# Will this change to a Trainium2 kernel pass its check?

The kernel runs 3 model parts in a row (aimv2, helium, llama1b) on the 8 cores of one Trainium2 chip. It is written with Tile and Bass and kept as a source tree under src/, which a build step joins into one file. The check builds it, runs it in the instruction-level simulator with the race detector on, and compares the outputs with a reference. The source before the change passes.

## The change

~~~diff
--- a/src/aimv2/attend.py
+++ b/src/aimv2/attend.py
@@ -1,3 +1,4 @@
+from src.aimv2 import config
 from src.common import consts, evac, pe, softmax
 def scores(nc, A, L, R, i):
     for part in (("a_kT", 0), ("a_kT", 1), ("a_qT", i // 2)):
@@ -30,6 +31,7 @@
     out = A.f32(bank)[:, (i % 2) * 128:(i % 2) * 128 + 128]
     return L.pe.up(pe.group(nc, out, ((A["a_v"][:, j, :], A["a_pT"][:, j, tok]) for j in range(4))))
 def hand_over(nc, A, L, R, h, bank, at):
-    out = A["a_mixT"][:, :].rearrange("p (s i t) -> p i s t", s=8, i=4)[:, 2 * h:2 * h + 2, :, :]
-    evac.leave(nc, A, L, R, "dve", bank, at, out, A.f32(bank)[:, 0:256].rearrange("p (i s t) -> p i s t", i=2, s=8))
+    for c in range(2):
+        out = A["a_mixT"][:, :].rearrange("p (s j t) -> p j s t", s=8, j=4)[:, config.BLOCKS.index(2 * h + c), :, :]
+        evac.leave(nc, A, L, R, "dve", bank, at, out, A.f32(bank)[:, c * 128:c * 128 + 128].rearrange("p (s t) -> p s t", s=8))
 
--- a/src/aimv2/close.py
+++ b/src/aimv2/close.py
@@ -17,9 +17,9 @@
     n = output.factor(nc, A, L, R, A[f"a_sq{h}"], A[f"a_rs{h}"][:, :], at, 1024, config.NEXT_EPS)
     L.act.hold(nc.vector, n)
     L.dve.hold(nc.vector, L.dve.n)
-    t, w = 16 - 16 * h, 16 + 16 * h
-    L.dve.up(nc.vector.tensor_tensor(out=A[f"a_u{h}"][:, :, :], in0=A[f"a_y{h}"][:, :, t:t + w],
-                                     in1=A[f"a_rs{h}"][:, t:t + w].unsqueeze(1).to_broadcast((128, 8, w)), op=ALU.mult))
+    w = 32 - 16 * h
+    L.dve.up(nc.vector.tensor_tensor(out=A[f"a_u{h}"][:, :, :], in0=A[f"a_y{h}"][:, :, 0:w],
+                                     in1=A[f"a_rs{h}"][:, 0:w].unsqueeze(1).to_broadcast((128, 8, w)), op=ALU.mult))
     L.dve.last(A[f"a_u{h}"])
 def rows(nc, A, L, R, h):
     n = {}
--- a/src/aimv2/config.py
+++ b/src/aimv2/config.py
@@ -2,6 +2,7 @@
 EPS = 1e-5
 NEXT_EPS = 1e-6
 SCALE = 0.088388348
+BLOCKS = (1, 2, 3, 0)
 F_CHUNKS = ((0, 128), (128, 128), (256, 96))
 TENSORS = [
     ("a_x", (128, 4, 1024), BF), ("a_xr", (64, 1024), BF), ("a_g2", (128, 2, 8), BF), ("a_g", (128, 2, 8), F32),
@@ -19,7 +20,7 @@
         (f"a_hm{_h}", (128, 8, 32), BF), (f"a_hmT{_h}", (128, 8, 8, 32), BF),
         (f"a_sil{_h}", (128, 3, 256), BF), (f"a_hid{_h}", (128, 3, 256), BF),
         (f"a_y{_h}", (128, 8, 32), BF), (f"a_sq{_h}", (128, 8, 32), BF), (f"a_rs{_h}", (128, 32), F32),
-        (f"a_u{_h}", (128, 8, 16 + 16 * _h), BF), (f"a_uT{_h}", (128, 8, 8, 16 + 16 * _h), BF), (f"a_rows{_h}", (32, 2, 1024), BF),
+        (f"a_u{_h}", (128, 8, 32 - 16 * _h), BF), (f"a_uT{_h}", (128, 8, 8, 32 - 16 * _h), BF), (f"a_rows{_h}", (32, 2, 1024), BF),
     ]
     for _p in range(2):
         TENSORS += [(f"a_yp{_h}{_p}", (128, 8, 4, 32), BF), (f"a_rp{_h}{_p}", (128, 8, 4, 32), BF)]
--- a/src/aimv2/loads.py
+++ b/src/aimv2/loads.py
@@ -1,4 +1,5 @@
 from concourse import bass
+from src.aimv2 import config
 from src.common import consts
 def interleaved(w):
     return w[:, :].rearrange("(p k) m -> p k m", k=8)
@@ -16,8 +17,8 @@
            part=A["a_wo"][:, 4 * g:4 * g + 4, :], key=("a_wo", g))
 def second(nc, A, W, ins, pid):
     x = ins["aimv2_x"]
-    for i in range(4):
-        W.load("a_xr", x[bass.ds(pid * 16 + 128 * i, 16), :], part=A["a_xr"][i * 16:(i + 1) * 16, :], key=("a_xr", i))
+    for j, block in enumerate(config.BLOCKS):
+        W.load("a_xr", x[bass.ds(pid * 16 + 128 * block, 16), :], part=A["a_xr"][j * 16:(j + 1) * 16, :], key=("a_xr", j))
 def third(nc, A, W, ins, table):
     W.load("a_wg", interleaved(ins["aimv2_w_gate"]))
     W.load("a_wu", interleaved(ins["aimv2_w_up"]))
--- a/src/aimv2/stages.py
+++ b/src/aimv2/stages.py
@@ -99,15 +99,12 @@
     with K.section(f"aimv2_rows{h}") as (nc, A, L, W, R):
         closing.rows(nc, A, L, R, h)
         L.ends(A, pe=f"a_y{h} consts")
-    if h == 0:
-        K.X.move(K.A["h_x20"][:, 0, :], K.A["a_rows0"][16:32, :, :].rearrange("t c n -> t (c n)"), rearrange="R t (S n) -> S (R t) n",
-                 sizes=dict(S=8))
-    else:
-        K.X.move(K.A["h_x21"][:, :, :], K.A["a_rows1"][:, :, :].rearrange("t c n -> t (c n)"),
-                 rearrange="R (i t) (S n) -> S (R t) i n", sizes=dict(i=2, t=16, S=8))
+    blocks = 2 - h
+    K.X.move(K.A[f"h_x2{h}"][:, :, :], K.A[f"a_rows{h}"][0:16 * blocks, :, :].rearrange("t c n -> t (c n)"),
+             rearrange="R (i t) (S n) -> S (R t) i n", sizes=dict(i=blocks, t=16, S=8))
 def result(K, h):
-    y0, rows = K.A["a_y0A"], K.A[f"a_rows{h}"]
+    y0, rows, blocks = K.A["a_y0A"], K.A[f"a_rows{h}"], config.BLOCKS[2 * h:2 * h + 2]
     def pairs(r):
-        return [(y0[16 * r:16 * r + 16, 2 * h + i, :], rows[16 * i:16 * i + 16, 0, :]) for i in range(2)]
-    K.X.to_first(y0[:, 2 * h:2 * h + 2, :], pairs)
+        return [(y0[16 * r:16 * r + 16, block, :], rows[16 * j:16 * j + 16, 0, :]) for j, block in enumerate(blocks)]
+    K.X.to_first([y0[:, block, :] for block in blocks], pairs)
 
--- a/src/common/exchange.py
+++ b/src/common/exchange.py
@@ -34,7 +34,7 @@
                 self.handle.remote_dma(dst, src, remote_sem=arrived, local_sem=read, pid=to.peer_pid,
                                        routing_id=to.peer_routing_id, dma_engine_mask=to.peer_dma_mask)
             if rank == 0:
-                self.handle.wait_inc(arrived, total, acquire=[out])
+                self.handle.wait_inc(arrived, total, acquire=out)
         sent.append(pairs)
     def close(self):
         self.settle("last")
--- a/src/common/layout.py
+++ b/src/common/layout.py
@@ -6,7 +6,7 @@
     (("a_wo",), ("l_KT", "l_wo")),
     (("h_wq", "h_wk", "h_wv"),
      ("h_qb", "h_t2", "h_qr", "h_p0", "h_p1", "h_p2", "l_wk", "l_pT", "l_dg", "l_vx", "l_M", "l_kn", "l_a", "l_b")),
-    (("l_K",), ("h_pT1", "h_pT2", "l_p")),
-    (("a_wg", "a_wu", "a_wd"), ("l_V20", "l_V21", "l_yp", "l_qk", "l_v"), ("l_y2",)),
+    (("l_K",), ("h_pT2", "l_p", "l_y2")),
+    (("a_wg", "a_wu", "a_wd"), ("l_V20", "l_V21", "l_yp", "l_qk", "l_v", "h_pT1", "h_y10", "h_y11", "h_y12")),
 )
 
--- a/src/helium/config.py
+++ b/src/helium/config.py
@@ -6,7 +6,7 @@
     ("h_fq", (128, 8, 256), BF), ("h_fk", (128, 8, 128), BF), ("h_fv", (128, 8, 128), BF),
     ("h_cs", (128, 2, 3, 64), BF), ("h_cs2", (128, 2, 3, 64, 2), BF), ("h_csT", (128, 2, 384), BF),
     ("h_qb", (128, 4, 384), BF), ("h_t2", (128, 3, 384), BF), ("h_qr", (128, 3, 384), BF),
-    ("h_v", (128, 3, 128), BF), ("h_x20", (128, 1, 256), BF), ("h_x21", (128, 2, 256), BF),
+    ("h_v", (128, 3, 128), BF), ("h_x20", (128, 2, 256), BF), ("h_x21", (128, 1, 256), BF),
     ("h_scout", (128, 2, 16), BF), ("h_scoutA", (128, 8, 2, 16), BF), ("h_x3", (128, 2, 16), BF), ("h_x3A", (128, 8, 2, 16), BF),
 ]
 for _i in range(3):
--- a/src/helium/output.py
+++ b/src/helium/output.py
@@ -11,11 +11,11 @@
     L.dve.last(A["h_x3"])
     L.pe.last(A["h_wo"], A["h_scoutA"], A["h_x20"], A["consts"])
 def block(nc, A, L, R, i):
-    bank, x2 = R.take(nc.tensor), A["h_x21" if i else "h_x20"]
+    bank, x2 = R.take(nc.tensor), A[f"h_x2{i // 2}"]
     out = A.f32(bank)[:, 0:256]
     n = L.pe.up(pe.group(nc, out, ((A[f"h_mixA{i}"][:, j // 2, j % 2, :], A["h_wo"][:, j, :]) for j in range(16))))
     L.pe.hold(nc.vector, n)
-    L.dve.up(nc.vector.tensor_tensor(out=A[f"h_y1{i}"][:, :], in0=out, in1=x2[:, max(i - 1, 0), :], op=ALU.add))
+    L.dve.up(nc.vector.tensor_tensor(out=A[f"h_y1{i}"][:, :], in0=out, in1=x2[:, i % 2, :], op=ALU.add))
     R.free(bank, L.dve)
     L.dve.last(A[f"h_y1{i}"], x2)
     L.pe.last(A["h_wo"], A[f"h_mixA{i}"])
--- a/src/helium/qkv.py
+++ b/src/helium/qkv.py
@@ -1,20 +1,14 @@
 from src.common import consts, evac, pe
 HEADS = (("h_fk", 0), ("h_fq", 0), ("h_fq", 128), ("h_fv", 0))
-def pair(nc, A, L, R, part, first, on):
-    w, u = 128 * (1 + part), A[f"a_uT{part}"]
+def pair(nc, A, L, R, i, first, on):
+    u, t, tok = A[f"a_uT{i // 2}"], 16 * (i % 2), slice(i * 128, (i + 1) * 128)
     bank = R.take(nc.tensor)
+    psum = A.f32(bank)[:, 0:256].rearrange("p (c t) -> p c t", c=2)
     for c in range(2):
         name, at = HEADS[first + c]
-        out = A.f32(bank)[:, c * w:(c + 1) * w].rearrange("p (r t) -> p r t", r=8)
-        last = pe.group(nc, out, ((A[name][:, k, at:at + 128], u[:, :, k, :]) for k in range(8)))
-    n = L.pe.up(last)
-    for c in range(2):
-        dst = A["h_qb"][:, first + c, 128 * part:128 * part + w]
-        src = A.f32(bank)[:, c * w:(c + 1) * w]
-        evac.leave(nc, A, L, R, on, bank, n, dst.rearrange("p (i r t) -> p r i t", r=8, t=16),
-                   src.rearrange("p (r i t) -> p r i t", r=8, t=16))
-def values(nc, A, L, R, part):
-    blocks = (0,) if part == 0 else (1, 2)
-    evac.turned(nc, A, L, R, "act", [A["h_qb"][:, 3, i * 128:(i + 1) * 128] for i in blocks], consts.get(A, "ident"),
-                128, 128, A["h_v"][:, blocks[0]:blocks[-1] + 1, :], "p (i e) -> p i e", e=128)
+        last = pe.group(nc, psum[:, c, :].rearrange("p (r t) -> p r t", r=8),
+                        ((A[name][:, k, at:at + 128], u[:, :, k, t:t + 16]) for k in range(8)))
+    evac.leave(nc, A, L, R, on, bank, L.pe.up(last), A["h_qb"][:, first:first + 2, tok], psum)
+def values(nc, A, L, R, i):
+    evac.turned(nc, A, L, R, "act", [A["h_qb"][:, 3, i * 128:(i + 1) * 128]], consts.get(A, "ident"), 128, 128, A["h_v"][:, i, :])
 
--- a/src/helium/rope.py
+++ b/src/helium/rope.py
@@ -1,22 +1,17 @@
 from concourse import mybir
 from src.common import consts
 ALU = mybir.AluOpType
-def turn(nc, A, L, R, part):
-    w = 128 * (1 + part)
-    tok = slice(128 * part, 128 * part + w)
+def turn(nc, A, L, R, i):
+    tok = slice(i * 128, (i + 1) * 128)
     qb, t2, qr = (A[n][:, 0:3, tok] for n in ("h_qb", "h_t2", "h_qr"))
-    cos, sin = A["h_csT"][:, 0, tok], A["h_csT"][:, 1, tok]
-    groups = ((0, 3),) if part == 0 else ((0, 2), (2, 3))
-    banks = []
-    for a, b in groups:
-        bank = R.take(nc.tensor)
-        out = A.f32(bank)[:, 0:(b - a) * w].rearrange("p (h t) -> p h t", h=b - a)
-        banks.append((a, b, out, bank, L.pe.up(nc.tensor.matmul(out, consts.get(A, "swap"), qb[:, a:b, :], start=True, stop=True))))
-    L.dve.up(nc.vector.tensor_tensor(out=qr, in0=qb, in1=cos.unsqueeze(1).to_broadcast((128, 3, w)), op=ALU.mult))
-    for a, b, out, bank, n in banks:
-        L.pe.hold(nc.vector, n)
-        n = L.dve.up(nc.vector.tensor_tensor(out=t2[:, a:b, :], in0=out, in1=sin.unsqueeze(1).to_broadcast((128, b - a, w)), op=ALU.mult))
-        R.free(bank, L.dve)
+    cos, sin = (A["h_csT"][:, c, tok].unsqueeze(1).to_broadcast((128, 3, 128)) for c in range(2))
+    bank = R.take(nc.tensor)
+    psum = A.f32(bank)[:, 0:384].rearrange("p (h t) -> p h t", h=3)
+    n = L.pe.up(nc.tensor.matmul(psum, consts.get(A, "swap"), qb, start=True, stop=True))
+    L.dve.up(nc.vector.tensor_tensor(out=qr, in0=qb, in1=cos, op=ALU.mult))
+    L.pe.hold(nc.vector, n)
+    n = L.dve.up(nc.vector.tensor_tensor(out=t2, in0=psum, in1=sin, op=ALU.mult))
+    R.free(bank, L.dve)
     L.dve.hold(nc.vector, n)
     L.dve.up(nc.vector.tensor_tensor(out=qr, in0=qr, in1=t2, op=ALU.add))
 
--- a/src/helium/stages.py
+++ b/src/helium/stages.py
@@ -1,15 +1,15 @@
 from src.helium import attend as attention
 from src.helium import output as projection
 from src.helium import qkv, rope
-def project(K, p):
-    with K.section(f"helium_qkv{p}") as (nc, A, L, W, R):
+def project(K, i):
+    with K.section(f"helium_qkv{i}") as (nc, A, L, W, R):
         for first in (0, 2):
-            qkv.pair(nc, A, L, R, p, first, "dve" if first else "act")
-        L.ends(A, pe=f"a_uT{p} h_fq h_fk h_fv", act="h_qb", dve="h_qb")
-def turn(K, p):
-    with K.section(f"helium_rope{p}") as (nc, A, L, W, R):
-        rope.turn(nc, A, L, R, p)
-        qkv.values(nc, A, L, R, p)
+            qkv.pair(nc, A, L, R, i, first, "dve" if first else "act")
+        L.ends(A, pe=f"a_uT{i // 2} h_fq h_fk h_fv", act="h_qb", dve="h_qb")
+def turn(K, i):
+    with K.section(f"helium_rope{i}") as (nc, A, L, W, R):
+        rope.turn(nc, A, L, R, i)
+        qkv.values(nc, A, L, R, i)
         L.ends(A, pe="h_qb consts", act="h_v", dve="h_qb h_t2 h_qr h_csT")
 def scores(K, i):
     with K.section(f"helium_scores{i}") as (nc, A, L, W, R):
@@ -29,8 +29,6 @@
         L.ends(A, pe=f"h_v h_pT{i}")
     if i == 0:
         K.X.move(K.A["h_scoutA"][:, :, :, :], K.A["h_scout"][:, :, :], repeat="R p h t -> S p R h t")
-    else:
-        send(K, i)
 def send(K, i):
     K.X.move(K.A[f"h_mixA{i}"][:, :, :, :], K.A[f"h_mix{i}"][:, :, :], repeat="R p h t -> S p R h t")
 def scout(K):
@@ -41,5 +39,5 @@
     with K.section(f"helium_output{i}") as (nc, A, L, W, R):
         projection.block(nc, A, L, R, i)
     y1 = K.A[f"h_y1A{i}"]
-    K.X.to_first(y1[:, :, :], lambda r: [(y1[:, r, :], K.A[f"h_y1{i}"][:, :])])
+    K.X.to_first([y1[:, :, :]], lambda r: [(y1[:, r, :], K.A[f"h_y1{i}"][:, :])])
 
--- a/src/llama1b/stages.py
+++ b/src/llama1b/stages.py
@@ -51,7 +51,7 @@
 def output(K):
     with K.section("llama1b_output") as (nc, A, L, W, R):
         projection.parts(nc, A, L, R)
-    K.X.to_first(K.A["l_rp"][:, :], lambda r: [(K.A["l_rp"][16 * r:16 * r + 16, :], K.A["l_yp"][:, :])])
+    K.X.to_first([K.A["l_rp"][:, :]], lambda r: [(K.A["l_rp"][16 * r:16 * r + 16, :], K.A["l_yp"][:, :])])
 def total(K):
     with K.section("llama1b_total") as (nc, A, L, W, R):
         projection.total(nc, A, L, R, projection.residual(nc, A, L, R))
--- a/src/schedule.py
+++ b/src/schedule.py
@@ -28,43 +28,46 @@
         helium.turn_weights(K, 0)
         helium.mix(K, 0)
         aimv2.close(K)
+        helium.project(K, 1)
+        helium.turn(K, 1)
         aimv2.rows(K, 1)
+        helium.scores(K, 1)
+        helium.divide(K, 1)
+        helium.turn_weights(K, 1)
+        helium.mix(K, 1)
         llama.pairs(K, "K")
         helium.scout(K)
         helium.send(K, 0)
+        helium.send(K, 1)
         aimv2.result(K, 0)
         aimv2.result(K, 1)
         llama.keys(K, range(8))
         K.warm(3)
-        helium.project(K, 1)
+        helium.project(K, 2)
         K.warm(3)
         llama.merge(K)
         llama.gain(K)
-        helium.turn(K, 1)
+        helium.turn(K, 2)
         K.warm(4)
         llama.project(K)
-        K.warm(2)
+        helium.output(K, 0)
         llama.place(K)
-        for i in (1, 2):
-            helium.scores(K, i)
+        helium.scores(K, 2)
         llama.scores(K)
-        helium.divide(K, 1)
-        helium.turn_weights(K, 1)
+        helium.divide(K, 2)
+        helium.turn_weights(K, 2)
         llama.exponents(K)
-        helium.divide(K, 2)
         llama.pairs(K, "V", (0,))
+        helium.mix(K, 2)
+        helium.send(K, 2)
         llama.divide(K)
-        helium.mix(K, 1)
-        helium.turn_weights(K, 2)
         llama.turn_weights(K)
         llama.pairs(K, "V", (1,))
-        helium.mix(K, 2)
         llama.mix(K)
-        helium.output(K, 0)
+        helium.output(K, 1)
         store(K, outs[0][:, :].rearrange("(i p) n -> p i n", p=128), K.A["a_y0A"][:, :, :])
         store_block(K, outs, 0)
         llama.output(K)
-        helium.output(K, 1)
         helium.output(K, 2)
         store_block(K, outs, 1)
         llama.total(K)
~~~

## Review

The diff edits the shared-memory table in src/common/layout.py: h_pT1 moves to another group, l_y2 joins h_pT2 and l_p, and h_y10, h_y11, h_y12 are added. This read asks which tensors each group puts over which bytes, and in what order.

~~~text
$ cat -n src/common/layout.py | sed -n '1,60p'
1	REGIONS = (
2	    (("a_x", "a_hs", "a_hT", "a_wq", "a_wk", "a_wv", "a_qT", "a_kT", "a_v", "a_mixT"),
3	     ("a_sil0", "a_sil1", "a_hid0", "a_hid1", "l_K2", "l_V", "l_w")),
4	    (("a_p",), ("a_yp00", "a_yp01"), ("a_rows0",)),
5	    (("a_pT",), ("a_yp10", "a_yp11"), ("a_rows1",)),
6	    (("a_wo",), ("l_KT", "l_wo")),
7	    (("h_wq", "h_wk", "h_wv"),
8	     ("h_qb", "h_t2", "h_qr", "h_p0", "h_p1", "h_p2", "l_wk", "l_pT", "l_dg", "l_vx", "l_M", "l_kn", "l_a", "l_b")),
9	    (("l_K",), ("h_pT1", "h_pT2", "l_p")),
10	    (("a_wg", "a_wu", "a_wd"), ("l_V20", "l_V21", "l_yp", "l_qk", "l_v"), ("l_y2",)),
11	)
~~~

The table shows tuples of groups per region; the change puts l_y2 with h_pT2 and l_p after l_K, and puts h_pT1 and h_y10 to h_y12 beside l_V20 to l_v after a_wg, a_wu, a_wd. Where in src/ are REGIONS and the tensors l_K, h_pT, h_y1, l_y2, l_p, a_wd named?

~~~text
$ grep -rnE 'REGIONS|"l_K"|l_K |h_pT|h_y1|l_y2|"l_p"|l_p |a_wd|h_x2|l_yp' src
src/aimv2/stages.py:62:        L.ends(A, pe=f"a_wd a_hid{h}")
src/aimv2/stages.py:103:        K.X.move(K.A["h_x20"][:, 0, :], K.A["a_rows0"][16:32, :, :].rearrange("t c n -> t (c n)"), rearrange="R t (S n) -> S (R t) n",
src/aimv2/stages.py:106:        K.X.move(K.A["h_x21"][:, :, :], K.A["a_rows1"][:, :, :].rearrange("t c n -> t (c n)"),
src/aimv2/config.py:9:    ("a_wo", (128, 8, 1024), BF), ("a_wg", (128, 8, 352), BF), ("a_wu", (128, 8, 352), BF), ("a_wd", (128, 3, 1024), BF),
src/aimv2/mlp.py:30:                            ((A["a_wd"][0:w, m, k::8], A[f"a_hid{h}"][0:w, m, :]) for m, (_, w) in enumerate(config.F_CHUNKS)))
src/aimv2/loads.py:30:        W.load("a_wd", down[0:256, cols].rearrange("(m p) n -> p m n", p=128), part=A["a_wd"][:, 0:2, cols], key=("a_wd", c))
src/aimv2/loads.py:31:    W.load("a_wd", down[256:352, :], part=A["a_wd"][0:96, 2, :], key=("a_wd", 2))
src/schedule.py:72:        store(K, outs[2][:, :], K.A["l_y2"][:, :])
src/schedule.py:77:    store(K, outs[1][i * 128:(i + 1) * 128, :], K.A[f"h_y1A{i}"][:, :, :].rearrange("p r n -> p (r n)"))
src/common/arena.py:20:        for generations in layout.REGIONS:
src/common/layout.py:1:REGIONS = (
src/common/layout.py:9:    (("l_K",), ("h_pT1", "h_pT2", "l_p")),
src/common/layout.py:10:    (("a_wg", "a_wu", "a_wd"), ("l_V20", "l_V21", "l_yp", "l_qk", "l_v"), ("l_y2",)),
src/llama1b/stages.py:54:    K.X.to_first(K.A["l_rp"][:, :], lambda r: [(K.A["l_rp"][16 * r:16 * r + 16, :], K.A["l_yp"][:, :])])
src/llama1b/mix.py:3:    evac.turned(nc, A, L, R, "act", [A["l_p"][:, j * 128:(j + 1) * 128] for j in range(4)], consts.get(A, "ident", 64)[:, 0:64],
src/llama1b/mix.py:5:    L.ends(A, pe="l_p consts", act="l_pT")
src/llama1b/config.py:8:    ("l_K", (128, 16, 4, 64), BF), ("l_V", (128, 16, 4, 64), BF), ("l_K2", (128, 8, 4, 2, 64), BF), ("l_V20", (128, 4, 4, 2, 64), BF),
src/llama1b/config.py:13:    ("l_vx", (64, 2, 64), BF), ("l_stat", (64, 8), F32), ("l_p", (64, 512), BF), ("l_pT", (128, 4, 64), BF),
src/llama1b/config.py:14:    ("l_dg", (64, 64), BF), ("l_M", (128, 2, 16), BF), ("l_yp", (16, 2048), BF), ("l_rp", (128, 2048), BF), ("l_y2", (16, 2048), BF),
src/llama1b/output.py:6:                     16, 512, A["l_yp"][:, cols])
src/llama1b/output.py:7:    L.ends(A, pe="l_M l_wo", act="l_yp", dve="l_yp")
src/llama1b/output.py:25:        evac.leave(nc, A, L, R, "dve" if n % 2 else "act", bank, at, A["l_y2"][:, cols], out)
src/llama1b/output.py:26:    L.ends(A, pe="l_rp consts", act="l_y2", dve="l_y2")
src/llama1b/scores.py:14:    st, p, s, sn = A["l_stat"], A["l_p"], A.f32(old)[0:64, :], A.f32(new)[0:64, 0:1]
src/llama1b/scores.py:25:    L.ends(A, act="l_p l_stat", dve="l_stat")
src/llama1b/scores.py:27:    st, p, one = A["l_stat"], A["l_p"], consts.get(A, "ident", 64)[:, 0:64]
src/helium/stages.py:25:        L.ends(A, pe=f"h_p{i} consts", act=f"h_pT{i}", dve=f"h_pT{i}" if i == 2 else "")
src/helium/stages.py:29:        L.ends(A, pe=f"h_v h_pT{i}")
src/helium/stages.py:43:    y1 = K.A[f"h_y1A{i}"]
src/helium/stages.py:44:    K.X.to_first(y1[:, :, :], lambda r: [(y1[:, r, :], K.A[f"h_y1{i}"][:, :])])
src/helium/config.py:9:    ("h_v", (128, 3, 128), BF), ("h_x20", (128, 1, 256), BF), ("h_x21", (128, 2, 256), BF),
src/helium/config.py:14:    TENSORS += [(f"h_stat{_i}", (128, 3, 2), F32), (f"h_p{_i}", (128, 2, _n), BF), (f"h_pT{_i}", (128, _i + 1, 2, 128), BF),
src/helium/config.py:16:                (f"h_y1{_i}", (128, 256), BF), (f"h_y1A{_i}", (128, 8, 256), BF)]
src/helium/config.py:17:RECEIVED = ("h_x20", "h_x21", "h_scoutA", "h_x3A", "h_mixA0", "h_mixA1", "h_mixA2", "h_y1A0", "h_y1A1", "h_y1A2")
src/helium/output.py:9:        last = pe.group(nc, out[:, n * 16:(n + 1) * 16], [(A["h_x20"][0:32, 0, n::2], consts.get(A, "odd", 32))] + pairs)
src/helium/output.py:12:    L.pe.last(A["h_wo"], A["h_scoutA"], A["h_x20"], A["consts"])
src/helium/output.py:14:    bank, x2 = R.take(nc.tensor), A["h_x21" if i else "h_x20"]
src/helium/output.py:18:    L.dve.up(nc.vector.tensor_tensor(out=A[f"h_y1{i}"][:, :], in0=out, in1=x2[:, max(i - 1, 0), :], op=ALU.add))
src/helium/output.py:20:    L.dve.last(A[f"h_y1{i}"], x2)
src/helium/attend.py:26:    m, out = 2 * (i + 1), A[f"h_pT{i}"][:, :, :, :].rearrange("p j h t -> p (j h t)")
(41 lines in all)
~~~

REGIONS is used in src/common/arena.py line 20, and helium/output.py line 9 reads h_x20[0:32, 0] as the scout's residual, which stays helium block 0 after the change. This read asks how arena.py turns generations into offsets and waits.

~~~text
$ cat -n src/common/arena.py | sed -n '1,80p'
1	from src.common import layout
2	from src.common.dtypes import BF, F32
3	BASE = 16512
4	def width(shape, dtype):
5	    n = 2 if dtype == BF else 4
6	    for s in shape[1:]:
7	        n *= s
8	    return (n + 31) // 32 * 32
9	class Arena:
10	    def __init__(self, nc):
11	        self.nc, self.end, self.t, self.ready = nc, BASE, {}, {}
12	        self.banks = [nc.alloc_psum_tensor(f"bank{i}", (128, 512), F32) for i in range(8)]
13	    def place(self, name, shape, dtype=BF):
14	        t = self.nc.alloc_sbuf_tensor_at(name, tuple(shape), dtype, offset=self.end)
15	        self.end += width(shape, dtype)
16	        self.t[name] = t
17	        return t
18	    def plan(self, *tables):
19	        todo = {name: (shape, dtype) for table in tables for name, shape, dtype in table}
20	        for generations in layout.REGIONS:
21	            start = top = self.end
22	            for names in generations:
23	                self.end = start
24	                for name in names:
25	                    self.place(name, *todo.pop(name))
26	                top = max(top, self.end)
27	            self.end = top
28	        for name, (shape, dtype) in todo.items():
29	            self.place(name, shape, dtype)
30	    def __getitem__(self, name):
31	        return self.t[name]
32	    def f32(self, b):
33	        return self.banks[b][:, :]
34	    def bf16(self, b):
35	        return self.banks[b][:, :].bitcast(BF)
~~~

The same grep shows aimv2/stages.py lines 103 and 106 moving a_rows0 and a_rows1 into h_x20 and h_x21, both rewritten by the diff. This read asks how the attention blocks, a_mixT and the halves are handed from stage to stage.

~~~text
$ cat -n src/aimv2/stages.py | sed -n '1,80p'
1	from src.aimv2 import close as closing
2	from src.aimv2 import config, front, loads
3	from src.aimv2 import mlp as hidden
4	from src.aimv2 import output as projection
5	from src.common import norms, pe
6	from src.helium import angles, fold
7	from src.helium import loads as h_loads
8	from src.llama1b import loads as l_loads
9	def attention(K):
10	    with K.section("aimv2_attention") as (nc, A, L, W, R):
11	        nc.scalar.preload_act_table_set(norms.TABLES)
12	        loads.first(nc, A, W, K.ins, K.table)
13	        norms.constants(nc, A, L)
14	        loads.output(nc, A, W, K.ins, 0)
15	        K.pid = nc.sync.partition_id()
16	        loads.second(nc, A, W, K.ins, K.pid)
17	        loads.output(nc, A, W, K.ins, 1)
18	        loads.third(nc, A, W, K.ins, K.table)
19	        h_loads.small(nc, A, W, K.ins)
20	        l_loads.small(nc, A, W, K.ins)
21	        front.run(nc, A, L, W, R)
22	    K.X.move(K.A["a_mixS"][:, :, :], K.A["a_mixT"][:, :], "mix", rearrange="R e (S t) -> S e R t", sizes=dict(R=8, S=8, t=64))
23	def output(K):
24	    with K.section("helium_twice") as (nc, A, L, W, R):
25	        angles.twice(nc, A, L, W)
26	    with K.section("quiet_loads") as (nc, A, L, W, R):
27	        W.depth = 3
28	        for name in ("q", "k"):
29	            h_loads.raw(nc, A, W, K.ins, name)
30	        W.depth = 2
31	        loads.fourth(nc, A, W, K.ins)
32	        h_loads.raw(nc, A, W, K.ins, "v")
33	        h_loads.output(nc, A, W, K.ins)
34	        l_loads.cache(nc, A, W, K.ins, "K")
35	    K.warm(12)
36	    with K.section("aimv2_output") as (nc, A, L, W, R):
37	        n = projection.residual(nc, A, L, W, R)
38	        for g in range(2):
39	            s = projection.project(nc, A, L, R, g, n)
40	        pe.warm(nc, A, L, 2)
41	        n = projection.factor(nc, A, L, R, A["a_sq"], A["a_rs"][:, :], s, 1024, config.EPS)
42	        for h in range(2):
43	            projection.spread(nc, A, L, h, n)
44	        nc.scalar.preload_act_table_set("silu_and_others")
45	        L.ends(A, pe="a_wo a_mixS a_sq ones consts", act="a_xrT a_x1 a_sq a_rs eps", dve="a_xrT a_x1 a_xg a_g a_rs")
46	    for h in range(2):
47	        K.X.move(K.A[f"a_hmT{h}"][:, :, :, :], K.A[f"a_hm{h}"][:, :, :], repeat="R p k t -> S p R k t")
48	    with K.section("helium_fold_q") as (nc, A, L, W, R):
49	        fold.gains(nc, A, L, W)
50	        fold.chunks(nc, A, L, W, "q", range(8))
51	        L.ends(A, dve="h_g2 h_g")
52	        angles.turn(nc, A, L, R)
53	        pe.warm(nc, A, L, 28)
54	def send(K, h, p):
55	    K.X.move(K.A[f"a_rp{h}{p}"][:, :, :, :], K.A[f"a_yp{h}{p}"][:, :, :, :].rearrange("p s k t -> p (s k t)"), f"parts{h}",
56	             rearrange="R p (S k t) -> S p R k t", sizes=dict(R=8, S=8, k=4, t=32))
57	def down(K, h, p):
58	    with K.section(f"aimv2_down{h}{p}") as (nc, A, L, W, R):
59	        hidden.down(nc, A, L, R, h, p, 0)
60	        if h == 0:
61	            fold.chunks(nc, A, L, W, "v", (2 * p, 2 * p + 1))
62	        L.ends(A, pe=f"a_wd a_hid{h}")
63	    send(K, h, p)
64	def first_up(K):
65	    with K.section("aimv2_up0") as (nc, A, L, W, R):
66	        for n, (h, m) in enumerate(((0, 0), (0, 1), (0, 2), (1, 0))):
67	            hidden.up(nc, A, L, R, h, m)
68	            fold.chunks(nc, A, L, W, "k", (2 * n, 2 * n + 1))
69	        L.ends(A, pe="a_wg a_wu a_hmT0 a_hmT1", act="a_sil0 a_sil1", dve="a_sil1 a_hid1")
70	def second_up(K):
71	    with K.section("aimv2_up1") as (nc, A, L, W, R):
72	        for m in (1, 2):
73	            hidden.up(nc, A, L, R, 1, m)
74	            fold.chunks(nc, A, L, W, "v", (2 * m + 2, 2 * m + 3))
75	        nc.scalar.preload_act_table_set(norms.TABLES)
76	        pe.warm(nc, A, L, 6)
77	        for p in range(2):
78	            s = closing.reduce(nc, A, L, R, 0, p)
79	        pe.warm(nc, A, L, 2)
80	        closing.norm(nc, A, L, R, 0, s)
~~~

Arena.plan places each generation from the same start, with no wait of its own, so order must come from elsewhere; aimv2 stages shows the attention's a_mixT moved once, after front.run, into a_mixS. Which order do the stages that use the shared tensors have in src/schedule.py, before the diff's hunk?

~~~text
$ cat -n src/schedule.py | sed -n '1,80p'
1	from src.aimv2 import config as a_config
2	from src.aimv2 import stages as aimv2
3	from src.common import consts, kit
4	from src.helium import config as h_config
5	from src.helium import stages as helium
6	from src.llama1b import config as l_config
7	from src.llama1b import stages as llama
8	def run(tc, ins, outs):
9	    K = kit.Kit(tc, ins, (consts.TENSORS, a_config.TENSORS, h_config.TENSORS, l_config.TENSORS),
10	                a_config.RECEIVED + h_config.RECEIVED + l_config.RECEIVED)
11	    with K.exchanges():
12	        aimv2.attention(K)
13	        llama.constants(K)
14	        aimv2.output(K)
15	        aimv2.first_up(K)
16	        aimv2.down(K, 0, 0)
17	        aimv2.down(K, 0, 1)
18	        aimv2.second_up(K)
19	        aimv2.last_loads(K)
20	        aimv2.down(K, 1, 0)
21	        aimv2.down(K, 1, 1)
22	        K.warm(12)
23	        helium.project(K, 0)
24	        helium.turn(K, 0)
25	        helium.scores(K, 0)
26	        helium.divide(K, 0)
27	        aimv2.rows(K, 0)
28	        helium.turn_weights(K, 0)
29	        helium.mix(K, 0)
30	        aimv2.close(K)
31	        aimv2.rows(K, 1)
32	        llama.pairs(K, "K")
33	        helium.scout(K)
34	        helium.send(K, 0)
35	        aimv2.result(K, 0)
36	        aimv2.result(K, 1)
37	        llama.keys(K, range(8))
38	        K.warm(3)
39	        helium.project(K, 1)
40	        K.warm(3)
41	        llama.merge(K)
42	        llama.gain(K)
43	        helium.turn(K, 1)
44	        K.warm(4)
45	        llama.project(K)
46	        K.warm(2)
47	        llama.place(K)
48	        for i in (1, 2):
49	            helium.scores(K, i)
50	        llama.scores(K)
51	        helium.divide(K, 1)
52	        helium.turn_weights(K, 1)
53	        llama.exponents(K)
54	        helium.divide(K, 2)
55	        llama.pairs(K, "V", (0,))
56	        llama.divide(K)
57	        helium.mix(K, 1)
58	        helium.turn_weights(K, 2)
59	        llama.turn_weights(K)
60	        llama.pairs(K, "V", (1,))
61	        helium.mix(K, 2)
62	        llama.mix(K)
63	        helium.output(K, 0)
64	        store(K, outs[0][:, :].rearrange("(i p) n -> p i n", p=128), K.A["a_y0A"][:, :, :])
65	        store_block(K, outs, 0)
66	        llama.output(K)
67	        helium.output(K, 1)
68	        helium.output(K, 2)
69	        store_block(K, outs, 1)
70	        llama.total(K)
71	        store_block(K, outs, 2)
72	        store(K, outs[2][:, :], K.A["l_y2"][:, :])
73	def store(K, out, src):
74	    with K.tc.If(K.pid == 0):
75	        K.nc.sync.dma_start(out=out, in_=src)
76	def store_block(K, outs, i):
77	    store(K, outs[1][i * 128:(i + 1) * 128, :], K.A[f"h_y1A{i}"][:, :, :].rearrange("p r n -> p (r n)"))
~~~

The diff writes K.section, L.ends, L.dve.last, K.X.move, to_first, wait_inc and acquire, beside holds such as L.pe.hold and L.dve.hold. Which lines of src/common hold the definitions of section, ends, last, hold, move and to_first, and in which files?

~~~text
$ grep -rnE 'def |class |acquire|release|wait_inc' src/common
src/common/kit.py:4:class Kit:
src/common/kit.py:5:    def __init__(self, tc, ins, tables, received):
src/common/kit.py:14:    def exchanges(self):
src/common/kit.py:19:    def warm(self, count):
src/common/kit.py:23:    def section(self, name):
src/common/arena.py:4:def width(shape, dtype):
src/common/arena.py:9:class Arena:
src/common/arena.py:10:    def __init__(self, nc):
src/common/arena.py:13:    def place(self, name, shape, dtype=BF):
src/common/arena.py:18:    def plan(self, *tables):
src/common/arena.py:30:    def __getitem__(self, name):
src/common/arena.py:32:    def f32(self, b):
src/common/arena.py:34:    def bf16(self, b):
src/common/stream.py:1:class Stream:
src/common/stream.py:2:    def __init__(self, nc, A, lanes):
src/common/stream.py:5:    def open(self):
src/common/stream.py:8:    def load(self, name, src, part=None, key=None, queue=None):
src/common/stream.py:22:    def hold(self, engine, *keys):
src/common/lanes.py:2:class Lane:
src/common/lanes.py:3:    def __init__(self, home, name):
src/common/lanes.py:5:    def up(self, ins, by=1):
src/common/lanes.py:9:    def hold(self, engine, n):
src/common/lanes.py:13:    def last(self, *tensors):
src/common/lanes.py:15:class Lanes:
src/common/lanes.py:16:    def __init__(self, tc, loads):
src/common/lanes.py:20:    def engine(self, nc, on):
src/common/lanes.py:22:    def ends(self, A, **names):
src/common/lanes.py:27:    def section(self, name):
src/common/evac.py:4:def copy(nc, L, on, out, in_, scale=1.0):
src/common/evac.py:9:def leave(nc, A, L, R, on, bank, at, out, in_, scale=1.0):
src/common/evac.py:15:def product(nc, A, L, R, on, pairs, rows, columns, out):
src/common/evac.py:19:def turned(nc, A, L, R, on, blocks, ident, rows, width, out, view=None, **sizes):
src/common/consts.py:12:def table():
src/common/consts.py:15:    def at(name):
src/common/consts.py:29:def get(arena, name, rows=128):
src/common/ring.py:1:class Ring:
src/common/ring.py:2:    def __init__(self, A, banks):
src/common/ring.py:4:    def open(self):
src/common/ring.py:6:    def take(self, engine):
src/common/ring.py:15:    def keep(self, bank):
(67 lines in all)
~~~

The order puts every a_wd stage before helium.turn_weights 1 and llama.keys before turn_weights 2. What do the bodies of section, ends, last and hold do with waits and named tensors?

~~~text
$ grep -rnE '[a-z]' src/common/lanes.py
1:from contextlib import contextmanager
2:class Lane:
3:    def __init__(self, home, name):
4:        self.home, self.sem, self.n, self.seen = home, home.tc.alloc_semaphore(name), 0, {}
5:    def up(self, ins, by=1):
6:        ins.then_inc(self.sem, by)
7:        self.n += by
8:        return self.n
9:    def hold(self, engine, n):
10:        if n > self.seen.get(engine.engine, 0):
11:            engine.wait_ge(self.sem, n)
12:            self.seen[engine.engine] = n
13:    def last(self, *tensors):
14:        self.home.done.setdefault((self.sem, self.n), []).extend(t[:] for t in tensors)
15:class Lanes:
16:    def __init__(self, tc, loads):
17:        self.tc, self.done = tc, None
18:        self.pe, self.act, self.dve, self.pool = (Lane(self, n) for n in ("pe", "act", "dve", "pool"))
19:        self.loads = [Lane(self, f"load{i}") for i in range(loads)]
20:    def engine(self, nc, on):
21:        return (nc.vector, self.dve) if on == "dve" else (nc.scalar, self.act)
22:    def ends(self, A, **names):
23:        for lane, text in names.items():
24:            if text:
25:                getattr(self, lane).last(*(A[name] for name in text.split()))
26:    @contextmanager
27:    def section(self, name):
28:        lanes = [self.pe, self.act, self.dve, self.pool, *self.loads]
29:        for lane in lanes:
30:            lane.n, lane.seen = 0, {}
31:        self.done = {}
32:        with self.tc.tile_critical(name=name, done=self.done):
33:            yield
34:            for lane in lanes:
35:                if lane.n:
36:                    self.done.setdefault((lane.sem, lane.n), [])
37:        self.done = None
~~~

The diff's hunk at line 34 of src/common/exchange.py changes acquire from the one-item list [out] to out itself, and the changed callers of to_first pass a list. How does it count arrivals, and who releases source and destination?

~~~text
$ cat -n src/common/exchange.py | sed -n '1,60p'
1	from contextlib import contextmanager
2	from concourse.mybir import EngineType as E
3	from concourse.replica_groups import get_cc_xor_peer_info
4	GROUPS = [list(range(8))]
5	NODE = 128
6	def peer(core, distance):
7	    return get_cc_xor_peer_info(core, distance)
8	def engines(rank):
9	    return bin(peer(rank, rank).peer_dma_mask).count("1")
10	class Exchange:
11	    def __init__(self, tc, handle):
12	        self.tc, self.handle, self.used = tc, handle, 0
13	        self.groups, self.arms = {}, (self.slot(), [])
14	    def slot(self):
15	        self.used += 1
16	        return self.handle.sems[self.used - 1]
17	    def move(self, out, src, group="last", **pattern):
18	        arrived = self.slot()
19	        read, sources = self.groups.get(group) or self.groups.setdefault(group, (self.slot(), []))
20	        inc = self.handle.remote_dma_broadcast_einops(out, src, remote_sem=arrived, local_sem=read, **pattern)
21	        self.handle.wait_inc(arrived, inc, acquire=[out])
22	        sources.append(src)
23	    def settle(self, group):
24	        read, sources = self.groups.pop(group)
25	        self.handle.wait_inc(read, self.tc.nc.gpsimd.remote_dma_broadcast_local_sem_inc * len(sources),
26	                             acquire_for_writing=sources, block_collective=True)
27	    def to_first(self, out, pairs):
28	        arrived, (read, sent) = self.slot(), self.arms
29	        total = sum(engines(r) * len(pairs(r)) for r in range(8))
30	        for arm in self.tc.SwitchCoreId([E.Pool], n=NODE):
31	            rank = arm.logical % 8
32	            to = peer(arm.logical, rank)
33	            for dst, src in pairs(rank):
34	                self.handle.remote_dma(dst, src, remote_sem=arrived, local_sem=read, pid=to.peer_pid,
35	                                       routing_id=to.peer_routing_id, dma_engine_mask=to.peer_dma_mask)
36	            if rank == 0:
37	                self.handle.wait_inc(arrived, total, acquire=[out])
38	        sent.append(pairs)
39	    def close(self):
40	        self.settle("last")
41	        read, sent = self.arms
42	        for arm in self.tc.SwitchCoreId([E.Pool], n=NODE):
43	            rank = arm.logical % 8
44	            sources = [src for pairs in sent for _, src in pairs(rank)]
45	            self.handle.wait_inc(read, engines(rank) * len(sources), acquire_for_writing=sources, block_collective=True)
46	@contextmanager
47	def opened(tc, outs, count):
48	    with tc.collective(replica_groups=GROUPS, shared_outs=outs, sems=count) as handle:
49	        exchange = Exchange(tc, handle)
50	        yield exchange
51	        exchange.close()
~~~

Lanes.section gives tile_critical a done table, and exchange.py settles arm sources such as h_y1 at close; line 37 wraps out in a list, so the diff's lists fit. Which lines in src/llama1b/cache.py write or read l_K, l_V, l_V20 and l_V21?

~~~text
$ grep -rnE 'l_\{|l_V|l_K|l_qk|l_v"|l_v |W\.load|W\.hold|def |ends\(|\.last\(' src/llama1b/cache.py
2:def constants(nc, A, L):
5:    L.pool.last(A["l_Q"], A["l_ones"])
6:def angles(nc, A, L, W):
7:    W.hold(nc.gpsimd, ("l_cs", 0), ("l_cs", 1))
11:    L.pool.last(A["l_cs"], A["l_cos"], A["l_sin"])
12:def merge(nc, A, L, W, which):
13:    W.hold(nc.vector, "l_w" + which)
16:    L.dve.last(A["l_w"], A["l_w" + which])
17:def pairs(nc, A, L, W, which, c):
18:    W.hold(nc.vector, ("l_" + which, 2 * c), ("l_" + which, 2 * c + 1))
19:    out = A["l_K2"][:, 4 * c:4 * c + 4, :, :, :] if which == "K" else A[f"l_V2{c}"][:, :, :, :, :]
22:    L.dve.last(A["l_" + which], A["l_K2" if which == "K" else f"l_V2{c}"])
23:def turn(nc, A, L, R, a):
24:    evac.turned(nc, A, L, R, "act", [A["l_K2"][:, a, j, :, :].rearrange("p two e -> p (two e)") for j in range(4)],
25:                consts.get(A, "ident"), 128, 128, A["l_KT"][:, a, :])
26:    L.ends(A, pe="l_K2 consts", act="l_KT")
~~~

In cache.py lines 17-22, pairs reads l_K on the vector engine and lists it under dve.last, ahead of l_p and l_y2. Open hazards: PSUM banks live across sections when helium work moves between llama stages, SBUF growth, rows of a_rows. Where are banks kept, l_qk and l_v sized, a_rows filled?

~~~text
$ grep -rnE 'keep|kept|Ring\(|\("l_qk"|\("l_v"|a_rows|self\.(order|free|busy|held|at|next|use|left|banks)|def (scores|exponents|divide|place|merge|last_loads)' src
src/aimv2/stages.py:84:def last_loads(K):
src/aimv2/stages.py:103:        K.X.move(K.A["h_x20"][:, 0, :], K.A["a_rows0"][16:32, :, :].rearrange("t c n -> t (c n)"), rearrange="R t (S n) -> S (R t) n",
src/aimv2/stages.py:106:        K.X.move(K.A["h_x21"][:, :, :], K.A["a_rows1"][:, :, :].rearrange("t c n -> t (c n)"),
src/aimv2/stages.py:109:    y0, rows = K.A["a_y0A"], K.A[f"a_rows{h}"]
src/aimv2/config.py:22:        (f"a_u{_h}", (128, 8, 16 + 16 * _h), BF), (f"a_uT{_h}", (128, 8, 8, 16 + 16 * _h), BF), (f"a_rows{_h}", (32, 2, 1024), BF),
src/aimv2/close.py:33:        evac.leave(nc, A, L, R, "dve" if c else "act", bank, at, A[f"a_rows{h}"][:, 0, c * 512:(c + 1) * 512], A.f32(bank)[0:32, :])
src/aimv2/close.py:36:    L.dve.up(nc.vector.tensor_copy(out=A[f"a_rows{h}"][:, 1, :], in_=A[f"a_rows{h}"][:, 0, :]))
src/aimv2/close.py:37:    L.ends(A, act=f"a_rows{h}", dve=f"a_rows{h}")
src/aimv2/attend.py:2:def scores(nc, A, L, R, i):
src/aimv2/attend.py:8:def exponents(nc, A, L, R, i, bank, at):
src/aimv2/attend.py:16:def divide(nc, A, L, i, at):
src/common/kit.py:11:        self.W, self.R = stream.Stream(self.nc, self.A, self.L), ring.Ring(self.A, range(7))
src/common/kit.py:12:        self.X, self.pid, self.held = None, None, None
src/common/arena.py:12:        self.banks = [nc.alloc_psum_tensor(f"bank{i}", (128, 512), F32) for i in range(8)]
src/common/arena.py:13:    def place(self, name, shape, dtype=BF):
src/common/arena.py:33:        return self.banks[b][:, :]
src/common/arena.py:35:        return self.banks[b][:, :].bitcast(BF)
src/common/stream.py:4:        self.at, self.ticket, self.past, self.sent, self.depth = 0, {}, set(), [], len(lanes.loads)
src/common/stream.py:10:        lane = self.lanes.loads[self.at % len(self.lanes.loads)]
src/common/stream.py:11:        self.at += 1
src/common/layout.py:4:    (("a_p",), ("a_yp00", "a_yp01"), ("a_rows0",)),
src/common/layout.py:5:    (("a_pT",), ("a_yp10", "a_yp11"), ("a_rows1",)),
src/common/ring.py:3:        self.A, self.banks, self.at, self.credit, self.kept = A, banks, 0, {}, set()
src/common/ring.py:7:        while self.banks[self.at % len(self.banks)] in self.kept:
src/common/ring.py:8:            self.at += 1
src/common/ring.py:9:        bank = self.banks[self.at % len(self.banks)]
src/common/ring.py:10:        self.at += 1
src/common/ring.py:15:    def keep(self, bank):
src/common/ring.py:16:        self.kept.add(bank)
src/common/ring.py:19:        self.kept.discard(bank)
src/common/exchange.py:12:        self.tc, self.handle, self.used = tc, handle, 0
src/common/exchange.py:15:        self.used += 1
src/common/exchange.py:16:        return self.handle.sems[self.used - 1]
src/common/softmax.py:7:def exponents(nc, L, s, p, bias, total, at, scale=1.0):
src/build.py:181:    def place(name):
src/llama1b/stages.py:18:def merge(K):
src/llama1b/stages.py:33:def place(K):
src/llama1b/stages.py:36:def scores(K):
src/llama1b/stages.py:39:def exponents(K):
src/llama1b/stages.py:42:def divide(K):
(51 lines in all)
~~~

close.py lines 33 and 36 fill every row and both halves of a_rows, so the new slices are written; ring.py lines 7-8 skip kept banks; the list was cut before l_qk and l_v. Which stages keep and drop PSUM banks across the moved sections, and how large are l_qk and l_v?

~~~text
$ grep -rnE '\.held|keep\(|drop\(|\.(credit|kept)|R\.free|"l_qk", |"l_v", |discard|bank, at = |tile_critical|def leave|R\.take\(nc.scalar' src
src/aimv2/norm.py:34:        R.free(bank, L.dve)
src/aimv2/output.py:22:    R.free(bank, L.dve)
src/aimv2/output.py:36:    R.free(bank, L.act)
src/aimv2/mlp.py:16:    R.free(banks[0][0], L.act)
src/aimv2/mlp.py:20:    R.free(banks[1][0], L.dve)
src/aimv2/close.py:13:    R.free(bank, L.dve)
src/aimv2/attend.py:14:    R.free(bank, L.act)
src/aimv2/qkv.py:16:def leave(nc, A, L, R, held, h, name, on, at):
src/common/kit.py:12:        self.X, self.pid, self.held = None, None, None
src/common/lanes.py:32:        with self.tc.tile_critical(name=name, done=self.done):
src/common/evac.py:9:def leave(nc, A, L, R, on, bank, at, out, in_, scale=1.0):
src/common/evac.py:13:    R.free(bank, lane)
src/common/layout.py:10:    (("a_wg", "a_wu", "a_wd"), ("l_V20", "l_V21", "l_yp", "l_qk", "l_v"), ("l_y2",)),
src/common/ring.py:3:        self.A, self.banks, self.at, self.credit, self.kept = A, banks, 0, {}, set()
src/common/ring.py:5:        self.credit = {}
src/common/ring.py:7:        while self.banks[self.at % len(self.banks)] in self.kept:
src/common/ring.py:11:        if bank in self.credit:
src/common/ring.py:12:            lane, n = self.credit.pop(bank)
src/common/ring.py:15:    def keep(self, bank):
src/common/ring.py:16:        self.kept.add(bank)
src/common/ring.py:19:        self.kept.discard(bank)
src/common/ring.py:20:        self.credit[bank] = (lane, lane.n)
src/llama1b/stages.py:38:        K.held = scoring.run(nc, A, L, R)
src/llama1b/stages.py:41:        scoring.exponents(nc, A, L, R, *K.held)
src/llama1b/mix.py:22:    R.free(bank, L.dve)
src/llama1b/mix.py:23:    R.free(bank, L.act)
src/llama1b/config.py:12:    ("l_qk", (16, 5, 64), BF), ("l_v", (16, 64), BF), ("l_Q", (128, 8 * PITCH), BF), ("l_kn", (128, 8), BF),
src/llama1b/project.py:21:    R.free(other, L.act)
src/llama1b/rope.py:17:    R.free(bank, L.dve)
src/llama1b/rope.py:40:    R.free(bank, L.dve)
src/llama1b/scores.py:7:    new, old = R.keep(R.take(nc.tensor)), R.keep(R.take(nc.tensor))
src/llama1b/scores.py:17:    R.free(new, L.dve)
src/llama1b/scores.py:23:    R.free(old, L.act)
src/helium/output.py:19:    R.free(bank, L.dve)
src/helium/rope.py:19:        R.free(bank, L.dve)
src/helium/attend.py:19:        R.free(bank, L.act)
~~~

ring.py line 16 adds a bank to the kept set and line 19 takes it out, llama scores keeps two until exponents, l_qk takes 640 bytes and l_v 128, so the groups fit. A remaining question is the size-1 i in the h_x21 move: which lib lines define remote_dma_broadcast_einops, its dimension checks and the acquire list?

~~~text
$ grep -rnE 'def remote_dma_broadcast_einops|def _.*einops|einops.*(size|assert|raise)|def wait_inc|acquire: |in acquire|acquire or|size-1|unit dim' lib/concourse
(library or docs, not printed)
~~~

The grep pointed to lib/concourse/tile.py line 727, where wait_inc takes a sequence of APs for acquire, which fits the list now passed to it. Those lines did not show how a size-1 i is treated in remote_dma_broadcast_einops (tile.py line 952, bass.py line 811); that stays open and weighs little. Does the changed kernel pass the check?

## Verdict

1. The change orders aimv2 blocks as 1, 2, 3, 0, runs helium block by block and re-lays shared SBUF.
2. Values: hand_over, a_xr and result use the same BLOCKS order; close.py lines 33 and 36 fill all 32 rows and both halves of a_rows, so slices 0:32 and 0:16 are written. The scout (helium/output.py line 9) still reads helium block 0 in h_x20[:, 0].
3. h_pT1 is now written before llama.pairs K reads l_K; its move out of that region removes the conflict. It lies at 8192+4096+640+128=13056 over a_wd, whose last down stages precede it (schedule.py lines 20-21) and list a_wd under pe (aimv2/stages.py line 62). Enforcement by tile_critical from overlaps is likely; its code was not read.
4. l_y2, at 1536+1024=2560 over l_K, follows cache.py line 22, which lists l_K under dve, and overlaps neither h_pT2 nor l_p. h_y10 to h_y12 are in a last generation, so nothing later overwrites these sources, settled in exchange.py line 45.
5. Memory: 13056+1024+3*512=15616, below a_wg to a_wd's 5632+5632+6144=17408; 2560+4096=6656, below l_K's 8192. No growth.
6. PSUM: scores.py line 7 keeps two banks, which ring.py line 7 skips, so moved helium stages cannot take them.
7. Exchange order is the same on each core; sends precede dependent waits, so deadlock is unlikely. Open: the size-1 i in the h_x21 move, likely accepted.

Forecast: passes.

## The check

~~~text
tile_stack_aimv2_helium_llama1b.py: 43 modules, 1361 lines
Relative error of output 0 in the simulator: 3.955e-03
Relative error of output 1 in the simulator: 6.542e-03
Relative error of output 2 in the simulator: 7.873e-03
1 passed
~~~

## What the pass rests on

The check passed, so the layout held. h_pT1's move out of l_K's bytes looks decisive, because helium.turn_weights 1 now precedes llama.pairs K. Following cache.py line 18: which part of l_K does pairs read, on which engine, and into which tile?

~~~text
$ cat -n src/llama1b/cache.py | sed -n '12,26p'
12	def merge(nc, A, L, W, which):
13	    W.hold(nc.vector, "l_w" + which)
14	    at = 256 if which == "k" else 320
15	    L.dve.up(nc.vector.tensor_copy(out=A["l_w"][:, :, at:at + 64], in_=A["l_w" + which][:, :, :]))
16	    L.dve.last(A["l_w"], A["l_w" + which])
17	def pairs(nc, A, L, W, which, c):
18	    W.hold(nc.vector, ("l_" + which, 2 * c), ("l_" + which, 2 * c + 1))
19	    out = A["l_K2"][:, 4 * c:4 * c + 4, :, :, :] if which == "K" else A[f"l_V2{c}"][:, :, :, :, :]
20	    src = A["l_" + which][:, 8 * c:8 * c + 8, :, :].rearrange("p (a two) j e -> p a two j e", two=2)
21	    L.dve.up(nc.vector.tensor_copy(out=out.rearrange("p a j two e -> p a two j e"), in_=src))
22	    L.dve.last(A["l_" + which], A["l_K2" if which == "K" else f"l_V2{c}"])
23	def turn(nc, A, L, R, a):
24	    evac.turned(nc, A, L, R, "act", [A["l_K2"][:, a, j, :, :].rearrange("p two e -> p (two e)") for j in range(4)],
25	                consts.get(A, "ident"), 128, 128, A["l_KT"][:, a, :])
26	    L.ends(A, pe="l_K2 consts", act="l_KT")
~~~

pairs reads l_K[:, 8c:8c+8] on the vector engine and copies it to l_K2, so with c = 0 it needs the first bytes of l_K intact. Does the kernel fail on that read when h_pT1 lies on the start of l_K again?

The move of h_pT1 out of l_K's bytes guards the loaded K cache. The new order runs helium.turn_weights(K, 1) before llama.pairs(K, "K"), so h_pT1 at the start of that region would overwrite the first 1024 bytes per partition of l_K. Order is kept between the accesses, but in the wrong sense: the vector copy at cache.py line 21 would then read bytes last written through h_pT1, and the read check should report a conflict between l_K and h_pT1.

~~~diff
--- a/src/common/layout.py
+++ b/src/common/layout.py
@@ -6,7 +6,7 @@
     (("a_wo",), ("l_KT", "l_wo")),
     (("h_wq", "h_wk", "h_wv"),
      ("h_qb", "h_t2", "h_qr", "h_p0", "h_p1", "h_p2", "l_wk", "l_pT", "l_dg", "l_vx", "l_M", "l_kn", "l_a", "l_b")),
-    (("l_K",), ("h_pT2", "l_p", "l_y2")),
-    (("a_wg", "a_wu", "a_wd"), ("l_V20", "l_V21", "l_yp", "l_qk", "l_v", "h_pT1", "h_y10", "h_y11", "h_y12")),
+    (("l_K",), ("h_pT1", "h_pT2", "l_p", "l_y2")),
+    (("a_wg", "a_wu", "a_wd"), ("l_V20", "l_V21", "l_yp", "l_qk", "l_v", "h_y10", "h_y11", "h_y12")),
 )
 
~~~

Bad read: the build should succeed, and the simulator should stop at the vector copy of cache.py line 21, reporting that its read of l_K is potentially conflicting with h_pT1.

~~~text
tile_stack_aimv2_helium_llama1b.py: 43 modules, 1361 lines
E   concourse.bass_interp.WorkerFailure: Worker process crashed during simulation: 1 (exit code 1), 2 (exit code 1), 3 (exit code 1), 4 (exit code 1), 5 (exit code 1), 6 (exit code 1), 7 (exit code 1), 8 (exit code 1)
E   Worker 1 raised RuntimeError: Attempt to read data for sbuf tensor timed_kernel/l_K_139 (id: 51) accessed memory that's potentially conflicting with
E     - timed_kernel/h_pT1_140 (debug: Some(OpDebugInfo(OpDebugInfoData { op_name: None, tensorizer_id: None, filename: Some("tile_stack_aimv2_helium_llama1b.py"), lineno: Some(679), bass_funcname: Some("common_arena__Arena.place"), kernel_name: Some("test_tile_stack_aimv2_helium_llama1b:timed_kernel"), 
E    [len(self.mem_ids) = 143]
E   caused by RuntimeError: in instruction I-1641: OpDebugInfo(OpDebugInfoData { op_name: None, tensorizer_id: None, filename: Some("tile_stack_aimv2_helium_llama1b.py"), lineno: Some(1045), bass_funcname: Some("llama1b_cache__pairs"), kernel_name: Some("test_tile_stack_aimv2_helium_llama1b:timed_kernel"), 
E   (The other workers' errors are in this exception's `raised`, and on stderr.)
1 failed
~~~

## Why

In src/schedule.py the change runs helium.turn_weights(K, 1), which fills h_pT1, before llama.pairs(K, "K"), whose vector copy in src/llama1b/cache.py line 21 reads l_K. The change to src/common/layout.py takes h_pT1 out of l_K's region and places it over bytes of a_wd, whose last down stages come earlier in the schedule. With h_pT1 put back at the start of l_K's region, the run stopped in llama1b_cache__pairs on a read of l_K potentially conflicting with h_pT1. The runs do not isolate the other parts of the change, such as the new places of l_y2 and h_y10 to h_y12. Where h_pT1 shared l_K's bytes, the kernel passed with turn_weights 1 scheduled after pairs K and failed with it before; with their bytes apart, the earlier order passed.

Read before the verdict: src/common/layout.py:1-60, src/common/arena.py:1-80, src/aimv2/stages.py:1-80, src/schedule.py:1-80, src/common/exchange.py:1-60.
